# Will this change to a Trainium2 kernel pass its check?

The kernel runs 3 model parts in a row (gemma, jetmoe, whisper) on the 8 cores of one Trainium2 chip. It is written with Tile and Bass and kept as a source tree under src/, which a build step joins into one file. The check builds it, runs it in the instruction-level simulator with the race detector on, and compares the outputs with a reference. The source before the change passes.

## The change

~~~diff
--- a/src/common/plan.py
+++ b/src/common/plan.py
@@ -132,7 +132,7 @@
         "self_pT": 6,
         "self_mix": 5,
         "memT": (0, 1),
-        "kv_beside_sums": (4, 1),
+        "kv_beside_sums": (1, 4),
         "kv": (2, 3, 4),
         "kv_last": (6, 7),
         "columns": (5, 6),
--- a/src/whisper/order.py
+++ b/src/whisper/order.py
@@ -28,16 +28,15 @@
 def first_keys(k, banks):
     k.kv_banks, k.psum = "kv_beside_sums", borrowed(banks)
     k.bg = Background(k, kv_units(k), reads)
-    k.bg.run("T00 T01 k_bias K00 T10 T11 K01 K10 K11")
+    k.bg.run("T00 T01 k_bias T10 T11")
     k.bg.settle()
     k.psum = k.map.bank
 def first_norm(k, meanwhile):
     ln1_normalize(k)
-    k.bg.run("T20 T21")
+    k.bg.run("K00 K01 T20 T21")
     k.bg.settle()
-    k.warm(2, 4)
     ln1_transpose(k)
-    k.bg.run("K20 K21")
+    k.bg.run("K10 K11")
     k.bg.settle()
     out = residual_columns(k)
     project_qkv(k, 0)
@@ -54,35 +53,34 @@
     self_scores(k, 0)
     self_scores(k, 1)
     evacuate_v(k)
-    run("T30 T31 M0")
-    k.warm(1, 0)
+    run("K20 K21 T30")
+    k.warm(1, 1)
     self_softmax(k, 0)
     self_softmax(k, 1)
     self_mix_transpose(k, (0, 1))
-    k.warm(1, 0)
+    k.warm(1, 1)
     self_mix_o(k)
     gather_mix_o(k)
-    run("K30")
+    run("M0")
     self_transposes_c(k)
+    run("T31")
+    self_scores(k, 2)
     run("T40")
-    self_scores(k, 2)
-    run("T41")
     self_softmax(k, 2)
-    run("K31 T50")
+    run("K30 T41")
     self_mix_transpose(k, (2,))
     k.warm(1, 4)
     self_mix_c(k)
     gather_mix_c(k)
     row_tables(k)
     clear_middle_head(k)
-    run("T51 M2 K40")
-    k.bg.settle()
-    swap_k(k, 0, 4)
+    run("K31 T50 K40")
 def first_residual(k):
     run = k.bg.run
-    run("own K41")
+    run("own M2 T51")
+    swap_k(k, 0, 4)
     k.res1 = residual(k, "residual", k.xb, 4, 0, "res1")
-    o_projection(k, lambda: run("K50"), lambda: run("K51"))
+    o_projection(k, lambda: run("K41 K50"), lambda: run("K51"))
 def queries(k):
     bg = k.bg
     bg.run("norms M4 v_bias")
@@ -106,13 +104,13 @@
     swap_v(k, f, f + 1)
 def scores(k):
     cross_scores(k, 0)
-    cross_qc_tile(k)
     cross_softmax(k, 0)
     value(k, 2)
+    value(k, 3)
+    cross_qc_tile(k)
     cross_scores(k, 1)
     cross_softmax(k, 1)
     k.nc.scalar.preload_act_table_set("gelu_apprx_tanh_and_others")
-    value(k, 3)
     value(k, 4, load=False)
     cross_norm(k, 0)
     value(k, 5, load=False)
~~~

## Review

The change moves K-chain, transpose and M units between phases in src/whisper/order.py and swaps the bank pair kv_beside_sums in src/common/plan.py. Which files exist in src/, so that the units, banks and waits can be located?

~~~text
$ wc -l src/*
     1 src/NAME
   206 src/build.py
    52 src/common/arena.py
    25 src/common/constants.py
    32 src/common/context.py
   115 src/common/exchange.py
    15 src/common/handover.py
    50 src/common/matmul.py
    58 src/common/norms.py
    48 src/common/order.py
   156 src/common/plan.py
    24 src/common/registers.py
    56 src/common/ring.py
    36 src/common/spread.py
    19 src/common/steps.py
    68 src/common/stream.py
    25 src/common/topology.py
    22 src/common/types.py
    43 src/gemma/attention.py
    29 src/gemma/config.py
    28 src/gemma/down.py
    55 src/gemma/loads.py
    47 src/gemma/mlp.py
    42 src/gemma/oproj.py
   106 src/gemma/order_attention.py
    87 src/gemma/order_mlp.py
    75 src/gemma/plan.py
    74 src/gemma/qkv.py
    71 src/jetmoe/combine.py
    65 src/jetmoe/config.py
    54 src/jetmoe/dispatch.py
   116 src/jetmoe/down.py
    30 src/jetmoe/loads.py
   114 src/jetmoe/order.py
    95 src/jetmoe/overflow.py
    68 src/jetmoe/plan.py
    79 src/jetmoe/route.py
    85 src/jetmoe/routed.py
    61 src/jetmoe/shared.py
    17 src/main.py
   130 src/schedule.py
    59 src/whisper/columns.py
    25 src/whisper/config.py
   111 src/whisper/cross_attn.py
   100 src/whisper/cross_kv.py
    31 src/whisper/layer_norm.py
    38 src/whisper/loads.py
    98 src/whisper/mlp.py
   147 src/whisper/order.py
   104 src/whisper/plan.py
    73 src/whisper/prologue.py
    61 src/whisper/self_attn.py
  3426 total
~~~

The listing shows src/whisper/order.py with 147 lines, src/whisper/cross_kv.py and src/common/order.py. What does the phase order in lines 1 to 80 of src/whisper/order.py look like before the change, and which units run where?

~~~text
$ cat -n src/whisper/order.py | sed -n '1,80p'
1	from src.common.order import Background, look_back
2	from src.common.spread import feature_columns
3	from src.common.types import P
4	from src.whisper.columns import co_projection, o_projection, residual
5	from src.whisper.config import NK
6	from src.whisper.cross_attn import (
7	    cross_mix, cross_norm, cross_out, cross_q, cross_q_tiles, cross_qc_tile, cross_scores, cross_softmax,
8	    cross_spread, cross_transpose, fold_cq, spread_cq, swap_cq,
9	)
10	from src.whisper.cross_kv import borrowed, kv_units, reads, swap_k, swap_v
11	from src.whisper.layer_norm import ln1_normalize, ln1_transpose
12	from src.whisper.loads import late_loads
13	from src.whisper.mlp import (
14	    down, exchange_partials, final_residual, fold_up, gather_output, mlp, reduce_columns, store,
15	)
16	from src.whisper.prologue import clear_middle_head, constants, core_registers, qkv_bias, residual_columns, row_tables
17	from src.whisper.self_attn import (
18	    evacuate_qk, evacuate_v, gather_mix_c, gather_mix_o, project_qkv, self_mix_c, self_mix_o, self_mix_transpose,
19	    self_scores, self_softmax, self_transposes, self_transposes_c, swap_c,
20	)
21	def before_x(k):
22	    k.nc.scalar.preload_act_table_set("natural_log_exp_and_others")
23	    constants(k)
24	    core_registers(k)
25	def spread_vectors(k):
26	    feature_columns(k, k.rowsA, k.lnA, k.map.bank("ln_rows", [P, NK, 2]))()
27	    qkv_bias(k)
28	def first_keys(k, banks):
29	    k.kv_banks, k.psum = "kv_beside_sums", borrowed(banks)
30	    k.bg = Background(k, kv_units(k), reads)
31	    k.bg.run("T00 T01 k_bias K00 T10 T11 K01 K10 K11")
32	    k.bg.settle()
33	    k.psum = k.map.bank
34	def first_norm(k, meanwhile):
35	    ln1_normalize(k)
36	    k.bg.run("T20 T21")
37	    k.bg.settle()
38	    k.warm(2, 4)
39	    ln1_transpose(k)
40	    k.bg.run("K20 K21")
41	    k.bg.settle()
42	    out = residual_columns(k)
43	    project_qkv(k, 0)
44	    project_qkv(k, 1)
45	    out()
46	    evacuate_qk(k)
47	    swap_c(k)
48	    project_qkv(k, 2)
49	    meanwhile()
50	    k.kv_banks = "kv"
51	def self_attention(k):
52	    run, k.bg.loads = k.bg.run, late_loads(k)
53	    self_transposes(k)
54	    self_scores(k, 0)
55	    self_scores(k, 1)
56	    evacuate_v(k)
57	    run("T30 T31 M0")
58	    k.warm(1, 0)
59	    self_softmax(k, 0)
60	    self_softmax(k, 1)
61	    self_mix_transpose(k, (0, 1))
62	    k.warm(1, 0)
63	    self_mix_o(k)
64	    gather_mix_o(k)
65	    run("K30")
66	    self_transposes_c(k)
67	    run("T40")
68	    self_scores(k, 2)
69	    run("T41")
70	    self_softmax(k, 2)
71	    run("K31 T50")
72	    self_mix_transpose(k, (2,))
73	    k.warm(1, 4)
74	    self_mix_c(k)
75	    gather_mix_c(k)
76	    row_tables(k)
77	    clear_middle_head(k)
78	    run("T51 M2 K40")
79	    k.bg.settle()
80	    swap_k(k, 0, 4)
~~~

The listing gave src/whisper/cross_kv.py 100 lines, and its name suggests the K and V units of the background. How is each T, K and M unit defined there, which tiles does it read and write, and which banks does it take?

~~~text
$ cat -n src/whisper/cross_kv.py | sed -n '1,80p'
1	from itertools import count
2	from src.common.matmul import accumulate, affine, copy, turn
3	from src.common.types import ACT, ALU, BF16, DVE, F32, P, ts
4	from src.whisper.config import HF, NF, NK
5	from src.whisper.prologue import vector_units
6	def borrowed(tiles):
7	    def place(what, shape, dtype, turn):
8	        bank, (p, *dims) = tiles[turn % len(tiles)][:], shape
9	        bank = bank if dtype == F32 else bank.bitcast(dtype)
10	        if len(dims) == 1:
11	            return bank[0:p, 0 : dims[0]]
12	        return bank[0:p, 0 : dims[0] * dims[1]].rearrange("p (a c) -> p a c", a=dims[0])
13	    return place
14	def transpose(k, f, half):
15	    def unit():
16	        pt = k.psum("memT", [P, 5, P], BF16, half)
17	        k.last = turn(k.nc, k.const.ident, [(pt[:, a, :], k.mem[f][:, 5 * half + a :: NK]) for a in range(5)])
18	        dst = k.memT[:, 5 * half : 5 * half + 5, ts(f, P)]
19	        return lambda: copy(k.nc, (DVE, ACT)[half], dst, pt[:])
20	    return unit
21	def k_heads(k, f, n, bank):
22	    cell = {}
23	    dst, bias = k.kn[:, HF * n + 128 * f : HF * n + 128 * f + 128], k.b_ckf[:, n : n + 1]
24	    cols = slice(192 * n, 192 * n + 128)
25	    def multiply(half):
26	        pairs = [(k.w_ck[half][:, a, cols], k.memT[:, 5 * half + a, ts(f, P)]) for a in range(5)]
27	        k.last = accumulate(k.nc, cell["ps"][:], pairs, first=half == 0, last=half == 1)
28	    def first():
29	        cell["ps"] = bank([P, P])
30	        multiply(0)
31	    def second():
32	        multiply(1)
33	        ps = cell["ps"]
34	        if n == 0:
35	            return lambda: k.nc.vector.tensor_scalar(out=dst, in0=ps[:], scalar1=bias, scalar2=None, op0=ALU.add)
36	        return lambda: affine(k.nc, ACT, dst, ps[:], 1.0, bias)
37	    def whole():
38	        first()
39	        return second()
40	    return first, second, whole
41	def k_middle(k, f, bank):
42	    def unit():
43	        ps = bank([P, P])
44	        for a in range(NK):
45	            for b in range(2):
46	                k.nc.tensor.matmul(
47	                    ps[64 * b : 64 * b + 64, :], lhsT=k.w_ck[a // 5][:, a % 5, 128:192],
48	                    rhs=k.memT[:, a, ts(f + b, P)], start=a == 0, stop=a == NK - 1,
49	                )
50	        def out():
51	            for b in range(2):
52	                half = slice(64 * b, 64 * b + 64)
53	                affine(k.nc, ACT, k.kco[0:64, ts(f + b, P)], ps[half, :], 1.0, k.b_ckf[half, 2:3])
54	        return out
55	    return unit
56	def v_frames(k, f, bank):
57	    cell = {}
58	    def pairs(half):
59	        return [(k.memT[:, 5 * half + a, ts(f, P)], k.w_cv[half][:, a, :]) for a in range(5)]
60	    def first():
61	        cell["ps"] = bank([P, 320])
62	        k.last = accumulate(k.nc, cell["ps"][:], pairs(0), last=False)
63	    def second():
64	        ps = cell["ps"]
65	        k.last = accumulate(k.nc, ps[:], pairs(1), first=False)
66	        return lambda: k.nc.vector.tensor_tensor(out=k.vn[:, f, :], in0=ps[:], in1=k.b_cvb[:], op=ALU.add)
67	    return first, second
68	def reads(name, pending):
69	    return pending[0] == "T" and name[0] != "T" and pending[1] == name[1]
70	def kv_units(k):
71	    turns = count()
72	    def bank(shape):
73	        return k.psum(k.kv_banks, shape, F32, next(turns))
74	    units = vector_units(k, bank)
75	    for f in range(NF):
76	        v = v_frames(k, f, bank)
77	        for n in range(2):
78	            units[f"T{f}{n}"] = transpose(k, f, n)
79	            for part, unit in zip(("a", "b", ""), k_heads(k, f, n, bank)):
80	                units[f"K{f}{n}{part}"] = unit
~~~

The listing gave src/common/order.py 48 lines, a likely home of the Background class that the change relies on. How do run and settle order the units, and what do they refuse?

~~~text
$ cat -n src/common/order.py | sed -n '1,48p'
1	from concourse import mybir
2	from src.common.types import P
3	def run(steps, count=None):
4	    while count is None or count > 0:
5	        try:
6	            next(steps)
7	        except StopIteration:
8	            return
9	        if count is not None:
10	            count -= 1
11	def start_after(tc, what, earlier, reason="keep bulk loads out of the exchange's way"):
12	    data = mybir.DependencyInfo(mybir.DependencyClass.Sync, mybir.DependencyReason.DATA)
13	    tc.add_manual_dep(what, earlier.ins.name, data, reason=reason)
14	def ignore(tc, later, earlier, reason):
15	    for one in earlier:
16	        tc.declare_no_dep(later.ins, one.ins, reason=reason)
17	def look_back(nc, tiles):
18	    nc.sync.keepalive_nop([nc.sync.lower_ap(tile[:]) for tile in tiles])
19	WIDTH = 512
20	def make_zeros(k, region):
21	    zeros = k.map.tile(region, "zeros", [P, WIDTH])
22	    k.nc.vector.memset(zeros[:], 0.0)
23	    return zeros
24	class Warm:
25	    def __init__(self, k, zeros, place=None):
26	        self.k, self.zeros = k, zeros
27	        self.place = place or (lambda bank: k.map.bank(bank, [P, WIDTH]))
28	    def __call__(self, count, bank):
29	        out, zeros = self.place(bank), self.zeros
30	        for _ in range(count):
31	            self.k.nc.tensor.matmul(out[:], zeros[:, 0:P], zeros[:], start=True, stop=True)
32	class Background:
33	    def __init__(self, k, units, needs):
34	        self.k, self.units, self.needs = k, units, needs
35	        self.evacuate, self.pending = None, ""
36	        self.loads = []
37	    def run(self, names, load=True):
38	        for name in names.split():
39	            assert not self.pending or not self.needs(name, self.pending), (name, self.pending)
40	            after = self.units.pop(name)()
41	            self.settle()
42	            self.evacuate, self.pending = after, name
43	            if self.loads and load:
44	                self.k.stream.behind([self.loads.pop(0)], self.k.last)
45	    def settle(self):
46	        if self.evacuate:
47	            self.evacuate()
48	        self.evacuate, self.pending = None, ""
~~~

The lines showed Background.run emitting each unit and then, by settle at line 41, the pending evacuation of the unit before; the units that call bank in src/whisper/cross_kv.py draw next(turns), while a transpose passes its half. The diff changes line 135 of src/common/plan.py, the pair kv_beside_sums. How are the bank tables laid out around that line, and which other names share banks 1 and 4?

~~~text
$ cat -n src/common/plan.py | sed -n '78,156p'
78	    "late2": _on("arrive", 0, 8192),
79	}
80	PLAN = {"all": _ALL, "gemma": _GEMMA, "jetmoe": _JETMOE, "whisper": _WHISPER}
81	BANKS = {
82	    "gemma": {
83	        "xT": (0, 1, 6),
84	        "k": 2,
85	        "v": 3,
86	        "q": (4, 5),
87	        "rot": 7,
88	        "scores": 6,
89	        "pT": 1,
90	        "mix": 7,
91	        "g_a2": 0,
92	        "g_m2": 2,
93	        "y": (2, 3),
94	        "row_y": 1,
95	        "row_x": 7,
96	        "row_z": 0,
97	        "sum_y": 0,
98	        "sum_x": 6,
99	        "sum_z": 0,
100	        "x1T": 0,
101	        "r2": 6,
102	        "w_gate": (4, 2),
103	        "w_up": (5, 3),
104	        "w_gate_section": (0, 2, 4),
105	        "w_up_section": (1, 3, 5),
106	        "y2": (6, 7),
107	    },
108	    "jetmoe": {
109	        "route": 5,
110	        "weigh": 4,
111	        "all": tuple(range(N_BANKS)),
112	        "x_turned": (6, 0),
113	        "shared": (0, 0, 6, 0),
114	        "shared_turned": (6, 7),
115	        "shared_rows": (6, 7),
116	        "gathered": (1, 2, 3, 4, 5, 7),
117	        "dense": (1, 2, 3, 6),
118	        "cut": ({"vector": 0, "scalar": 1}, {"vector": 2, "scalar": 3}, {"vector": 4}, {"scalar": 5}),
119	        "turned": ((6, 7), (6, 7), (6, 7), (6, 7)),
120	        "sums": ({"vector": 0, "scalar": 1}, {"vector": 2, "scalar": 3}, {"vector": 2}, {"scalar": 3}),
121	    },
122	    "whisper": {
123	        "ln_rows": 5,
124	        "b_qkv": 4,
125	        "hT": (7, 5),
126	        "x_own": 4,
127	        "qk": 6,
128	        "v": 7,
129	        "qkT": 5,
130	        "qkcT": 7,
131	        "self_scores": (6, 5, 7),
132	        "self_pT": 6,
133	        "self_mix": 5,
134	        "memT": (0, 1),
135	        "kv_beside_sums": (4, 1),
136	        "kv": (2, 3, 4),
137	        "kv_last": (6, 7),
138	        "columns": (5, 6),
139	        "gram": 7,
140	        "cq_rows": 0,
141	        "cq_gb": 5,
142	        "cq": 7,
143	        "cqT": 7,
144	        "cqcT": 5,
145	        "cross_scores": (0, 3),
146	        "cross_pT": (0, 1, 3, 4),
147	        "norm": 0,
148	        "cross_mix": (2, 5),
149	        "upgb": 4,
150	        "x2T": 7,
151	        "up": (0, 1, 2, 3, 4),
152	        "spread3": 6,
153	        "down": (7, 5, 0),
154	        "reduce": 4,
155	    },
156	}
~~~

Lines 70 to 80 of src/whisper/cross_kv.py began kv_units with one shared counter for the kv banks. Where do M, V and the swaps stand, and what do swap_k and swap_v read and write?

~~~text
$ cat -n src/whisper/cross_kv.py | sed -n '80,100p'
80	                units[f"K{f}{n}{part}"] = unit
81	            units[f"V{f}{n}"] = v[n]
82	        if f % 2 == 0:
83	            units[f"M{f}"] = k_middle(k, f, bank)
84	    return units
85	def swap_k(k, lo, hi):
86	    at = slice(128 * lo, 128 * hi)
87	    def moves(par):
88	        other = (1 - par) * HF
89	        return [
90	            (1, [(k.kx[:, at], k.kn[:, other + 128 * lo : other + 128 * hi]), (k.kcr[0:64, at], k.kco[0:64, at])])
91	        ]
92	    k.ex.swap(moves).wait()
93	def swap_v(k, lo, hi):
94	    tiles = range(lo, hi)
95	    def moves(par):
96	        own, other = (0, 192) if par == 0 else (192, 0)
97	        to_sibling = [(k.vr[:, f, 0:128], k.vn[:, f, other : other + 128]) for f in tiles]
98	        to_sibling += [(k.vr[:, f, 128:192], k.vn[:, f, 128:192]) for f in tiles]
99	        return [(1, to_sibling), (0, [(k.vo[:, f, :], k.vn[:, f, own : own + 128]) for f in tiles])]
100	    k.ex.swap(moves).wait()
~~~

The units k_bias, own and norms come from vector_units in the prologue, as line 74 of src/whisper/cross_kv.py showed. Which bank and turn does each take, and which tiles do they write?

~~~text
$ cat -n src/whisper/prologue.py | sed -n '1,73p'
1	import concourse.bass as bass
2	from src.common.constants import select
3	from src.common.matmul import copy, product, turn
4	from src.common.registers import by_core
5	from src.common.spread import feature_columns, gather_columns, spread_row
6	from src.common.types import ACT, ALU, AX, BF16, DVE, P, PE
7	from src.whisper.config import CW, EPS, HF, MASKED, NA, NB, NK, T, TC
8	def core_registers(k):
9	    values = dict(
10	        o_at=lambda r: 32 * (r % 2), c_at=lambda r: 128 - 128 * (r % 2), col0=lambda r: CW * r,
11	        k_at=lambda r: HF * (r % 2), t_at=lambda r: TC * (r % 2),
12	    )
13	    for name, value in by_core(k, PE, k.nc.tensor, values).items():
14	        setattr(k, name, value)
15	def constants(k):
16	    nc = k.nc
17	    nc.gpsimd.memset(k.mask[:], 0.0)
18	    select(nc, k.mask[:], ALU.is_ge, MASKED, 0, 1, -1)
19	    nc.vector.memset(k.second[:, 0:1], 0.0)
20	    nc.vector.memset(k.second[:, 1:2], 1.0)
21	    nc.vector.memset(k.eps[:], EPS)
22	    for t in (k.QA, k.QB, k.QC):
23	        nc.vector.memset(t[:], 0.0)
24	    with nc.allow_low_precision("sums of one 1 and zeros"):
25	        by_row = k.const.ident[:].rearrange("p (r s) -> p s r", s=16)
26	        nc.vector.tensor_reduce(out=k.every16[:], in_=by_row, axis=AX, op=ALU.add)
27	def clear_middle_head(k):
28	    for t in (k.kco, k.kcr):
29	        k.nc.gpsimd.memset(t[64:128, :], 0.0)
30	def row_tables(k):
31	    nc = k.nc
32	    nc.gpsimd.memset(k.sel[:], 1.0)
33	    nc.gpsimd.memset(k.tok[:], 0.0)
34	    nc.gpsimd.memset(k.tokC[:], 0.0)
35	    for j, n in enumerate((NA, NB)):
36	        select(nc, k.sel[:, j, 0:64], ALU.is_ge, 0.0, n - 1, -1, 0)
37	        select(nc, k.sel[:, j, 64:128], ALU.is_ge, 0.0, -n, 1, 0)
38	        cols = k.tok[:, j, 0:NA] if j == 0 else k.tok[:, j, NA:T]
39	        select(nc, cols, ALU.not_equal, 1.0, 0, 1, -1)
40	        select(nc, cols, ALU.not_equal, 1.0, -n, 1, -1)
41	    select(nc, k.tokC[:], ALU.not_equal, 1.0, -2 * NB, 1, -1)
42	def qkv_bias(k):
43	    ps = k.map.bank("b_qkv", [T, 3, CW])
44	    spread_row(k, ps[:], k.b_qkv[:])
45	    copy(k.nc, ACT, k.b_qkvb[:], ps[:])
46	def own_columns(k, m):
47	    return bass.ds(k.col0 + m, CW // 2, 2)
48	def residual_columns(k):
49	    pt = k.map.bank("x_own", [80, 2, T], BF16)
50	    turn(k.nc, k.const.ident, [(pt[:, m, :], k.x[:, own_columns(k, m)]) for m in range(2)])
51	    return lambda: copy(k.nc, DVE, k.xb[:], pt[:])
52	def vector_units(k, bank):
53	    nc = k.nc
54	    def k_bias():
55	        ps = bank([P, 3])
56	        for n in range(2):
57	            gather_columns(k, ps[:, n : n + 1], k.b_ck[:, 192 * n : 192 * n + 128])
58	        for lo in (0, 64):
59	            gather_columns(k, ps[lo : lo + 64, 2:3], k.b_ck[:, 128:192])
60	        return lambda: copy(nc, DVE, k.b_ckf[:], ps[:])
61	    def norms():
62	        return feature_columns(k, k.rowsB, k.lnB, bank([P, NK, 4]))
63	    def own():
64	        ps = bank([80, 2, 7])
65	        for m in range(2):
66	            product(nc, ps[:, m, 0:4], k.rowsB[:, own_columns(k, m)], k.const.ident[:4, :4])
67	            gather_columns(k, ps[:, m, 4:7], k.rowsO[:, m::2])
68	        return lambda: copy(nc, DVE, k.own[:], ps[:])
69	    def v_bias():
70	        ps = bank([P, 320])
71	        spread_row(k, ps[:], k.b_cv[:])
72	        return lambda: copy(nc, ACT, k.b_cvb[:], ps[:])
73	    return dict(k_bias=k_bias, norms=norms, own=own, v_bias=v_bias)
~~~

The phases first_keys, first_norm and self_attention are likely called from src/schedule.py. In which order does that file call them, and which banks are lent to first_keys?

~~~text
$ cat -n src/schedule.py | sed -n '80,130p'
80	    place_x(w)
81	    gate_projection(j, w.x_landing)
82	    load_ring(j, RING, URGENT)
83	    up_projection(j)
84	def jetmoe_to_whisper(j, w):
85	    def hand_on(k, i):
86	        cols = batch_columns(i)
87	        n = min(cols.stop, D_WHISPER) - cols.start
88	        if n > 0:
89	            to_everyone(k.ex, w.x_landing, slice(cols.start, cols.start + n), k.near[i][0:OWN:TB, 0, 0:n])
90	    rows(j)
91	    place_first(w)
92	    place_keys(w)
93	    load_keys(w)
94	    load_ring(j, URGENT, None)
95	    load_first(w)
96	    w.warm = Warm(w, j.warm.zeros)
97	    before_x(w)
98	    first_keys(w, [j.bank[b] for b in j.map.banks("turned")[0]])
99	    for i in range(LAST):
100	        sum_batch(j, i)
101	        hand_on(j, i)
102	    handed_on = j.last_sum
103	    last_rows(j)
104	    spread_vectors(w)
105	    place_middle(w)
106	    load_second(w, handed_on)
107	    open_exchange(w)
108	    collect_first(j)
109	def whisper(j, w):
110	    place_small(w)
111	    first_norm(w, lambda: last_sums(j))
112	    end(j)
113	    place_late(w)
114	    self_attention(w)
115	    first_residual(w)
116	    store(j, 0)
117	    queries(w)
118	    settle(j)
119	    scores(w)
120	    store(j, 1)
121	    store(j, 2)
122	    mix(w)
123	    second_residual(w)
124	    whisper_mlp(w)
125	def run_program(g, j, w):
126	    gemma(g, j)
127	    gemma_to_jetmoe(g, j)
128	    jetmoe(g, j, w)
129	    jetmoe_to_whisper(j, w)
130	    whisper(j, w)
~~~

Hazard 1 is now open: in first_keys T10 and k_bias both use index 0 of the borrowed pair, and Background.run emits T10 before k_bias is copied. The other hazards to settle are banks 1 and 4, the inputs of swap_k, and bank 5. The diff moves cross_qc_tile behind value 3 and cross_softmax 0. What do cross_qc_tile, cross_scores, cross_softmax and cross_norm read and write, and in which banks do they lie?

~~~text
$ cat -n src/whisper/cross_attn.py | sed -n '1,80p'
1	import concourse.bass as bass
2	from src.common.exchange import slots
3	from src.common.matmul import accumulate, copy, product, scaled_sum, turn
4	from src.common.norms import exponentials, negative_max
5	from src.common.spread import split
6	from src.common.types import ACT, ALU, BF16, DVE, F32, P
7	from src.whisper.config import CW, HF, NA, NB, NK, SCALE, T, TC
8	from src.whisper.layer_norm import token_stats
9	def fold_cq(k):
10	    nc = k.nc
11	    rows = k.map.bank("cq_rows", [2, CW])
12	    pairs = [(k.lnB[:, a, 0:2], k.w_cq[:, a, :]) for a in range(NK)]
13	    k.last = accumulate(nc, rows[:], pairs + [(k.second[:], k.b_cq[:])])
14	    full = k.map.tile("late1", "cq_full", [2, CW], F32)
15	    copy(nc, DVE, full[:], rows[:])
16	    split(nc, k.cq_rows[:, 0, :], k.cq_rows[:, 1, :], full[:])
17	    for n in range(2):
18	        copy(nc, DVE, k.row_of[:, n, :], k.const.ident[0:2, n : n + 1].broadcast_to([2, T]))
19	def spread_cq(k):
20	    ps = k.map.bank("cq_gb", [T, 2, CW])
21	    for n in range(2):
22	        accumulate(k.nc, ps[:, n, :], [(k.row_of[:, n, :], k.cq_rows[:, part, :]) for part in range(2)])
23	    copy(k.nc, ACT, k.cq_gb[:], ps[:])
24	def cross_q(k):
25	    nc = k.nc
26	    ps = k.map.bank("cq", [T, CW])
27	    accumulate(nc, ps[:], [(k.X1[:, a, :], k.w_cq[:, a, :]) for a in range(NK)])
28	    nmean, rstd = token_stats(k, k.ST1, "ln2")
29	    tmp = k.map.tile("late1", "cq_tmp", [T, CW], F32)
30	    scaled_sum(nc, tmp[:], k.cq_gb[:, 0, :], nmean, ps[:])
31	    scaled_sum(nc, k.cq[:], tmp[:], rstd, k.cq_gb[:, 1, :])
32	def cross_q_tiles(k):
33	    pt = k.map.bank("cqT", [P, T], BF16)
34	    turn(k.nc, k.const.ident, [(pt[:], k.cq[:, bass.ds(k.o_at, 128)])])
35	    for tile, n, cols in ((k.QA, NA, slice(0, NA)), (k.QB, NB, slice(NA, T))):
36	        for h in range(2):
37	            p = slice(64 * h, 64 * h + 64)
38	            copy(k.nc, DVE, tile[p, n * h : n * h + n], pt[p, cols])
39	def cross_qc_tile(k):
40	    ptc = k.map.bank("cqcT", [64, TC])
41	    product(k.nc, ptc[:], k.cqc[:], k.const.ident[:T, bass.ds(k.t_at, TC)])
42	    copy(k.nc, DVE, k.QC[0:64, 2 * NB : 120], ptc[:])
43	def cross_scores(k, j):
44	    s = k.map.bank("cross_scores", [120, 3, 512], turn=j)
45	    flat = s[:].rearrange("p b n -> p (b n)")
46	    q = (k.QA, k.QB)[j]
47	    for lo, hi in ((0, 512), (512, 768), (768, 1024), (1024, 1280), (1280, 1536)):
48	        at = lo % HF
49	        if lo < HF:
50	            parts = [(q[:], k.kn[:, bass.ds(k.k_at + at, hi - lo)]), (k.QC[:], k.kco[:, at : at + hi - lo])]
51	        else:
52	            parts = [(q[:], k.kx[:, at : at + hi - lo]), (k.QC[:], k.kcr[:, at : at + hi - lo])]
53	        accumulate(k.nc, flat[:, lo:hi], parts[: 1 + j])
54	    k.scores = flat
55	def cross_softmax(k, j):
56	    jj, w = slice(j, j + 1), 2 * HF // (1 + j)
57	    negative_max(k.nc, k.c_nm[:, jj], k.c_mx[:, jj], k.scores, SCALE)
58	    for n in range(1 + j):
59	        cols = slice(w * n, w * n + w)
60	        exponentials(k.nc, k.P[j][:, cols], k.scores[:, cols], k.c_nm[:, jj], SCALE, k.c_sum[:, j + n : j + n + 1])
61	def cross_transpose(k, j, g):
62	    nc = k.nc
63	    pp = k.map.bank("cross_pT", [P, 6, 120], BF16, turn=2 * j + g)
64	    keys = [slice(128 * kt, 128 * kt + 128) for kt in range(6 * g, 6 * g + 6)]
65	    turn(nc, k.const.ident, [(pp[:, n, :], k.P[j][:, cols]) for n, cols in enumerate(keys)])
66	    dst = k.PT[:, 6 * g : 6 * g + 6, 0:192].rearrange("p n (h t) -> p n h t", h=2)
67	    if j == 0:
68	        copy(nc, DVE, dst[:, :, :, 0:NA], pp[:].rearrange("p n (h t) -> p n h t", h=2))
69	    else:
70	        copy(nc, DVE, dst[:, :, :, NA:T], pp[:, :, 0 : 2 * NB].rearrange("p n (h t) -> p n h t", h=2))
71	        copy(nc, ACT, k.PT[:, 6 * g : 6 * g + 6, 192:240], pp[:, :, 2 * NB : 120])
72	def cross_norm(k, j):
73	    nc = k.nc
74	    if j:
75	        nc.vector.tensor_tensor(out=k.c_sum[:, 1:2], in0=k.c_sum[:, 1:2], in1=k.c_sum[:, 2:3], op=ALU.add)
76	    rl = k.c_rl[:, j : j + 1]
77	    nc.vector.reciprocal(out=rl, in_=k.c_sum[:, j : j + 1])
78	    nc.vector.tensor_scalar_mul(k.c_R[:, j, :], k.tok[:, j, :], rl)
79	    if j:
80	        nc.vector.tensor_scalar_mul(k.c_RC[:], k.tokC[:], rl)
~~~

Hazard 1 turns on the value in b_ckf, written by the copy in k_bias. Which lines of src/ read or write b_ckf and b_ck, and does any later line write it anew?

~~~text
$ grep -rnE 'b_ckf|b_ck\b|kv_banks|k\.psum|borrowed' src
src/whisper/cross_kv.py:6:def borrowed(tiles):
src/whisper/cross_kv.py:16:        pt = k.psum("memT", [P, 5, P], BF16, half)
src/whisper/cross_kv.py:23:    dst, bias = k.kn[:, HF * n + 128 * f : HF * n + 128 * f + 128], k.b_ckf[:, n : n + 1]
src/whisper/cross_kv.py:53:                affine(k.nc, ACT, k.kco[0:64, ts(f + b, P)], ps[half, :], 1.0, k.b_ckf[half, 2:3])
src/whisper/cross_kv.py:73:        return k.psum(k.kv_banks, shape, F32, next(turns))
src/whisper/prologue.py:57:            gather_columns(k, ps[:, n : n + 1], k.b_ck[:, 192 * n : 192 * n + 128])
src/whisper/prologue.py:59:            gather_columns(k, ps[lo : lo + 64, 2:3], k.b_ck[:, 128:192])
src/whisper/prologue.py:60:        return lambda: copy(nc, DVE, k.b_ckf[:], ps[:])
src/whisper/config.py:22:    for n in ("b_ck", "b_cv"):
src/whisper/order.py:10:from src.whisper.cross_kv import borrowed, kv_units, reads, swap_k, swap_v
src/whisper/order.py:29:    k.kv_banks, k.psum = "kv_beside_sums", borrowed(banks)
src/whisper/order.py:33:    k.psum = k.map.bank
src/whisper/order.py:50:    k.kv_banks = "kv"
src/whisper/order.py:101:    k.kv_banks = "kv_last"
src/whisper/plan.py:12:    k.b_ck = m.tile("load1", "b_ck", [1, 320])
src/whisper/plan.py:29:    k.b_ckf = m.tile("keep", "b_ckf", [P, 3], F32)
src/whisper/loads.py:17:    k.stream.section("whisper_keys", [whole(k.b_ck, as_row(k.ins["b_ck"])), *keys])
~~~

Whether a wrong key bias matters in kn and kx depends on the shards: kn holds a core's own frames and kx those of its sibling. Which sizes and shards of mem, b_ck and w_ck does src/whisper/config.py give?

~~~text
$ cat -n src/whisper/config.py | sed -n '1,25p'
1	from src.common.types import EIGHT, PAIRS
2	T = 96
3	D = 1280
4	NK = 10
5	CW = 160
6	HF = 768
7	NF = 6
8	UP = 640
9	NM = 5
10	EPS = 1e-5
11	SCALE = 0.125
12	MASKED = -(2.0**100)
13	NA, NB, TC = 60, 36, 48
14	def input_shard_spec():
15	    spec = {"mem": ("hbm", None)}
16	    for n in ("w_q", "w_k", "w_v", "w_o", "w_cq", "w_co", "w_up"):
17	        spec[n] = (None, EIGHT)
18	    for n in ("b_q", "b_k", "b_v", "b_o", "b_cq", "b_co", "b_up", "b_down"):
19	        spec[n] = (EIGHT,)
20	    for n in ("w_ck", "w_cv"):
21	        spec[n] = (None, PAIRS)
22	    for n in ("b_ck", "b_cv"):
23	        spec[n] = (PAIRS,)
24	    spec["w_down"] = (EIGHT, None)
25	    return spec
~~~

config.py splits mem by hbm and b_ck by PAIRS. How does src/ define PAIRS?

~~~text
$ grep -rnE 'PAIRS|EIGHT|hbm|def topology|def peer|def arms' src
src/jetmoe/config.py:3:from src.common.types import EIGHT, N_CORES, P
src/jetmoe/config.py:51:        "w_gate": (EIGHT, None, None),
src/jetmoe/config.py:52:        "w_up": (EIGHT, None, None),
src/jetmoe/config.py:53:        "w_down": (EIGHT, None, None),
src/jetmoe/config.py:54:        "w_sg": (None, EIGHT),
src/jetmoe/config.py:55:        "w_su": (None, EIGHT),
src/jetmoe/config.py:56:        "w_sd": (None, EIGHT),
src/whisper/config.py:1:from src.common.types import EIGHT, PAIRS
src/whisper/config.py:15:    spec = {"mem": ("hbm", None)}
src/whisper/config.py:17:        spec[n] = (None, EIGHT)
src/whisper/config.py:19:        spec[n] = (EIGHT,)
src/whisper/config.py:21:        spec[n] = (None, PAIRS)
src/whisper/config.py:23:        spec[n] = (PAIRS,)
src/whisper/config.py:24:    spec["w_down"] = (EIGHT, None)
src/gemma/config.py:1:from src.common.types import EIGHT, N_CORES
src/gemma/config.py:19:        "w_q": (None, EIGHT),
src/gemma/config.py:20:        "w_k": (None, EIGHT),
src/gemma/config.py:21:        "w_v": (None, EIGHT),
src/gemma/config.py:22:        "w_o": (None, EIGHT),
src/gemma/config.py:23:        "g_a2": (EIGHT,),
src/gemma/config.py:24:        "g_m": (EIGHT,),
src/gemma/config.py:25:        "w_gate": (None, EIGHT),
src/gemma/config.py:26:        "w_up": (None, EIGHT),
src/gemma/config.py:27:        "w_down": (None, EIGHT),
src/gemma/config.py:28:        "g_m2": (EIGHT,),
src/common/types.py:17:EIGHT = ("core_a", "core_b", "hbm")
src/common/types.py:18:PAIRS = ("core_a", "core_b")
src/common/topology.py:14:    def arms(self, *engines):
src/common/topology.py:17:    def peer(self, arm, rank):
~~~

PAIRS lacks the hbm axis and mem is split by it, as src/common/types.py and src/whisper/config.py show. Does the check fail on the bias overwritten by T10?

## Verdict

1. The change drops K00 between k_bias and T10 (src/whisper/order.py line 31), delays K units, M2 and swap_k, and swaps kv_beside_sums.
2. borrowed (src/whisper/cross_kv.py 6-13) slices one existing bank tile by turn % 2. T00 has index 0, T01 index 1, k_bias counter 0, so index 0; T10 index 0.
3. Background.run (src/common/order.py 40-41) emits a unit before settling the previous one. Before, K00 (counter 1, the other bank) stood between, so k_bias was copied before T10 wrote.
4. Now T10's transposes write bytes 0 to 1279 (5*128*2) of the bank before the copy of ps[P, 3], bytes 0 to 11, is emitted. Both are slices of the same bank tile, so b_ckf receives transposed mem bits as F32.
5. b_ckf is written there alone and feeds kn and kco. A common offset would leave softmax unchanged, but mem is split by hbm, so siblings likely get different offsets, and their halves meet in cross_scores.
6. swap_k(0, 4): K00 to K31 and M2 are settled once T51 is emitted; closed. Bank 5: cqcT is emitted before cross_scores 1; closed. Banks 1 and 4: K10 and K11 are settled before x_own.
7. The check's tolerance was not seen; wrong values weigh most.

Forecast: wrong values.

## The check

~~~text
tile_stack_gemma_jetmoe_whisper_b.py: 50 modules, 3269 lines
Relative error of output 0 in the simulator: 7.878e-03
Relative error of output 1 in the simulator: 8.921e-03
Relative error of output 2 in the simulator: 6.096e-02
E   AssertionError: relative error 6.096367e-02 > 2e-2 in output 2
E   assert 0.060963670945741684 < 0.02
1 failed
~~~

## Finding the cause

The check failed as wrong values: output 2 has relative error 6.096e-02 against 2e-2, while outputs 0 and 1 lie at 7.878e-03 and 8.921e-03. This patch swaps T10 and T11 in first_keys, so the unit after k_bias writes the other bank. Does output 2 then come under 2e-2?

The message names output 2 with relative error 6.096e-02, and no race, uninitialized read or deadlock. Line 31 of src/whisper/order.py set it off: without K00, T10 follows k_bias directly. k_bias draws counter 0 and T10 passes half 0, and borrowed (src/whisper/cross_kv.py lines 6 to 13) gives both the same existing bank tile. Background.run (src/common/order.py lines 40 and 41) emits T10's transposes before k_bias's copy, so the copy at line 60 of src/whisper/prologue.py reads transposed mem bits and stores them in b_ckf as the key bias. Since mem is split by hbm, siblings get different biases and the softmax over both halves likely shifts. With T11 first, T11 uses index 1 and k_bias is settled before T10 is emitted.

~~~diff
--- a/src/whisper/order.py
+++ b/src/whisper/order.py
@@ -28,7 +28,7 @@
 def first_keys(k, banks):
     k.kv_banks, k.psum = "kv_beside_sums", borrowed(banks)
     k.bg = Background(k, kv_units(k), reads)
-    k.bg.run("T00 T01 k_bias T10 T11")
+    k.bg.run("T00 T01 k_bias T11 T10")
     k.bg.settle()
     k.psum = k.map.bank
 def first_norm(k, meanwhile):
~~~

The kernel likely builds and runs without a race, and output 2 falls below 2e-2, to about the size of the other two errors, since b_ckf is copied before T10 writes its bank. The check likely passes.

~~~text
tile_stack_gemma_jetmoe_whisper_b.py: 50 modules, 3269 lines
Relative error of output 0 in the simulator: 7.878e-03
Relative error of output 1 in the simulator: 8.921e-03
Relative error of output 2 in the simulator: 1.002e-02
1 passed
~~~

## Why

In first_keys (src/whisper/order.py), the change puts T10 directly after k_bias. borrowed (src/whisper/cross_kv.py) gives both index 0 of the lent pair, and Background.run (src/common/order.py) emits a unit before settling the previous one. T10's transposes therefore overwrite the bias columns before the copy into b_ckf. The check failed on output 2 at 6.096e-02 against 2e-2; exchanging only T10 and T11 gave 1.002e-02 and passed. That bears out the adjacency, but no run printed b_ckf or isolated how its wrong values reach output 2; differing offsets in the siblings' key halves remain a likely explanation. In first_keys, the order with T10 directly behind k_bias on the same borrowed tile failed, while the two orders with a unit on the other tile between them, K00 or T11, passed.

Read before the verdict: src/whisper/order.py:1-80, src/whisper/cross_kv.py:1-80, src/common/order.py:1-48, src/common/plan.py:78-156, src/whisper/cross_kv.py:80-100, src/whisper/prologue.py:1-73, src/schedule.py:80-130, src/whisper/cross_attn.py:1-80, src/whisper/config.py:1-25.
